# Will this change to a Trainium2 kernel pass its check?

The kernel runs 3 model parts in a row (loftr, citri, dsdec) on the 8 cores of one Trainium2 chip. It is written with Tile and Bass and kept as a source tree under src/, which a build step joins into one file. The check builds it, runs it in the instruction-level simulator with the race detector on, and compares the outputs with a reference. The source before the change passes.

## The change

~~~diff
--- a/src/citri/config.py
+++ b/src/citri/config.py
@@ -4,4 +4,5 @@
 CONV_N = 139
 NEXT = slice(117, 128, 2)
 VEC = dict(taps=0, g_a=88, b_a=96, b_up=104, b_down=112, b_sq=120, b_ex=121, ls=129)
+ORDER = (0, 4, 1, 5, 2, 6, 3, 7)
 
--- a/src/citri/conv.py
+++ b/src/citri/conv.py
@@ -1,4 +1,4 @@
-from src.citri.config import CONV_N, FIRST, OWN_IN, OWN_OUT, TAPS
+from src.citri.config import CONV_N, FIRST, ORDER, OWN_IN, OWN_OUT, TAPS
 from src.common.ops import OP, spread
 from src.common.gemm import product
 BANKS = (0, 1, 7)
@@ -10,24 +10,25 @@
     return n._replace(pool=n.pool + len(blocks))
 def edges(k, n):
     nc, a = k.nc, k.a
-    for engine, sem, first, m, e in ((nc.vector, k.dve, 128, 5, 2), (nc.gpsimd, k.pool, 122, 6, 3)):
-        engine.wait_ge(k.act, n.act)
-        engine.wait_ge(k.dve, n.dve)
-        engine.tensor_scalar(a.y0c[:, :, first:first + m], a.y0c[:, :, first:first + m], a.edge[:, e:e + 1], None, OP.mult).then_inc(sem, 1)
+    early, late = (128, 5, 2), (122, 6, 3)
+    for engine, sem, h, (first, m, e) in ((nc.gpsimd, k.pool, 0, early), (nc.gpsimd, k.pool, 0, late), (nc.vector, k.dve, 1, early), (nc.gpsimd, k.pool, 1, late)):
+        cols = a.y0c[:, 2 * h:2 * h + 2, first:first + m]
+        engine.wait_ge(*((k.act, n.act) if h else (k.dve, n.dve)))
+        engine.tensor_scalar(cols, cols, a.edge[:, e:e + 1], None, OP.mult).then_inc(sem, 1)
     at = 0
     for first, m in (*OWN_IN, (150, 32)):
         nc.gpsimd.tensor_copy(a.y0o[:, :, at:at + m], a.y0c[:, :, first:first + m]).then_inc(k.pool, 1)
         at += m
-    return n._replace(dve=n.dve + 1, pool=n.pool + 4)
-def run(k, n):
+    ready = (((k.pool, n.pool + 2),), ((k.pool, n.pool + 3), (k.dve, n.dve + 1)))
+    return n._replace(dve=n.dve + 1, pool=n.pool + 6), ready
+def run(k, n, ready):
     nc, a = k.nc, k.a
-    nc.tensor.wait_ge(k.act, n.act)
-    nc.tensor.wait_ge(k.dve, n.dve)
-    nc.tensor.wait_ge(k.pool, n.pool - 3)
-    for b in range(8):
-        out = a.f32(BANKS[b // 3])[:, (b % 3) * CONV_N:(b % 3 + 1) * CONV_N]
+    for s, b in enumerate(ORDER):
+        for sem, value in ready[s // 4] if s % 4 == 0 else ():
+            nc.tensor.wait_ge(sem, value)
+        out = a.f32(BANKS[s // 3])[:, (s % 3) * CONV_N:(s % 3 + 1) * CONV_N]
         ins = product(k, out, ((a.diag[:, b, j, :], a.y0c[:, b % 4, FIRST + j:FIRST + j + CONV_N]) for j in range(TAPS)))
-        if b in (2, 5, 7):
+        if s in (2, 5, 7):
             ins.then_inc(k.pe, 1)
     return n._replace(pe=n.pe + 3)
 def parts(a, i):
--- a/src/citri/norm.py
+++ b/src/citri/norm.py
@@ -1,5 +1,5 @@
 from src.citri import conv
-from src.citri.config import VEC
+from src.citri.config import ORDER, VEC
 from src.common import consts, norms
 def run(k, n, pe):
     nc, a = k.nc, k.a
@@ -18,9 +18,10 @@
                      [(a.c2[:, s, :], a.c2q[:, s, :], 2 * i + 2) for i, s in enumerate(spans)])
     n = norms.deviation(k, n, a.ones10[:], 3, 128, [(a.c2q[:, b, :], n.act - 2 + b // 3) for b in range(8)], a.eps[:, 1:2], a.rs3[:])
     consts.warm(k, 6, 18)
-    return norms.scale(k, n, a.c2, a.rs3[:], a.h3, 128, a.vc2[:, VEC["g_a"]:VEC["g_a"] + 8])
+    return norms.scale(k, n, a.c2, a.rs3[:], a.h3, 128, a.vc2, [VEC["g_a"] + b for b in ORDER])
 def bias(k, n):
     k.nc.vector.wait_ge(k.act, n.act)
-    k.nc.vector.tensor_copy(k.a.h3[:, :, 128:129], k.a.vc2[:, VEC["b_a"]:VEC["b_a"] + 8].unsqueeze(2)).then_inc(k.dve, 1)
+    bias = k.a.vc2[:, VEC["b_a"]:VEC["b_a"] + 8].rearrange("p (h q) -> p q h", h=2)
+    k.nc.vector.tensor_copy(k.a.h3[:, :, 128].rearrange("p (q h) -> p q h", h=2), bias).then_inc(k.dve, 1)
     return n._replace(dve=n.dve + 1)
 
--- a/src/citri/up.py
+++ b/src/citri/up.py
@@ -1,4 +1,4 @@
-from src.citri.config import VEC
+from src.citri.config import ORDER, VEC
 from src.citri.pair import HALF
 from src.citri.plan import WUP
 from src.common import stream
@@ -13,8 +13,8 @@
         out = a.f32(o % 4)
         if o >= 4 or not own:
             nc.tensor.wait_ge(k.act, n.act + o - 3)
-        ready = [[(k.dve, n.dve - 7 + i), stream.landed(k, WUP + i // 4)] if own and o == 0 else [] for i in range(8)]
-        product(k, out[:, 0:width], ((block(a.wup, i, o), x[:, i, 0:width], *ready[i]) for i in range(8))).then_inc(k.pe, 1)
+        ready = [[(k.dve, n.dve - 7 + i), stream.landed(k, WUP + b // 4)] if own and o == 0 else [] for i, b in enumerate(ORDER)]
+        product(k, out[:, 0:width], ((block(a.wup, b, o), x[:, i, 0:width], *ready[i]) for i, b in enumerate(ORDER))).then_inc(k.pe, 1)
         if own:
             at = VEC["b_up"] + o
             nc.vector.wait_ge(k.pe, n.pe + o + 1)
--- a/src/common/norms.py
+++ b/src/common/norms.py
@@ -25,11 +25,10 @@
     nc.scalar.wait_ge(k.act, n.act + 1)
     nc.scalar.activation(out=rstd, in_=rstd, func=AF.Exp, scale=-0.5).then_inc(k.act, 1)
     return n._replace(pe=n.pe + 1, act=n.act + 2)
-def scale(k, n, c, rstd, out, width, gain):
+def scale(k, n, c, rstd, out, width, vectors, gains):
     nc = k.nc
     nc.vector.wait_ge(k.act, n.act)
-    blocks = c.shape[1]
-    for b in range(blocks):
-        nc.vector.scalar_tensor_tensor(out[:, b, 0:width], c[:, b, :], gain[:, b:b + 1], rstd, OP.mult, OP.mult).then_inc(k.dve, 1)
-    return n._replace(dve=n.dve + blocks)
+    for b, g in enumerate(gains):
+        nc.vector.scalar_tensor_tensor(out[:, b, 0:width], c[:, b, :], vectors[:, g:g + 1], rstd, OP.mult, OP.mult).then_inc(k.dve, 1)
+    return n._replace(dve=n.dve + len(gains))
 
--- a/src/loftr/mlp.py
+++ b/src/loftr/mlp.py
@@ -20,7 +20,7 @@
                      [(a.c1[:, 2 * h:2 * h + 2, :], a.c1q[:, 2 * h:2 * h + 2, :], h + 1) for h in range(2)])
     n = norms.deviation(k, n, a.ones5[:], 0, NP, [(a.c1q[:, b, :], n.act - 1 + b // 2) for b in range(4)], a.eps[:, 0:1], a.rs2[:])
     consts.warm(k, 1, 16)
-    return norms.scale(k, n, a.c1, a.rs2[:], a.h2, NP, a.vc1[:, VEC["g_m"]:VEC["g_m"] + 4])
+    return norms.scale(k, n, a.c1, a.rs2[:], a.h2, NP, a.vc1, [VEC["g_m"] + b for b in range(4)])
 def bias(k, n):
     k.nc.vector.wait_ge(k.act, n.act)
     k.nc.vector.tensor_copy(k.a.h2[:, :, NP:NP + 1], k.a.vc1[:, VEC["b_m"]:VEC["b_m"] + 4].unsqueeze(2)).then_inc(k.dve, 1)
@@ -49,11 +49,10 @@
         ins = product(k, out, ((block(a.wmdown, i, o), a.hid1[:, i, :], *[(k.act, n.act - 7 + i)] * (o == 0)) for i in range(8)), start=False, shared=True)
         if o % 2:
             ins.then_inc(k.pe, 1)
-    nc.vector.wait_ge(k.pe, n.pe + 1)
-    nc.scalar.wait_ge(k.pe, n.pe + 2)
     for o in range(4):
         src = a.f32(5 + o // 2)[:, (o % 2) * NP:(o % 2) * NP + NP]
         bias = a.vc1[:, VEC["b_mdown"] + o:VEC["b_mdown"] + o + 1]
+        (nc.vector, nc.scalar)[o // 2].wait_ge(k.pe, n.pe + o // 2 + 1)
         if o < 2:
             nc.vector.tensor_scalar(a.y0c[:, o, :], src, bias, None, OP.add).then_inc(k.dve, 1)
         else:
--- a/src/schedule.py
+++ b/src/schedule.py
@@ -54,9 +54,9 @@
         n = mlp.down(k, n)
         stream.run(k, plan1.WMUP, load.weights(k, "w_mup", "w_mdown"))
         stream.run(k, plan2.WUP, load2.second(k, o.pe))
-        n = conv.edges(k, n)
+        n, ready = conv.edges(k, n)
         load3.latent(k)
-        n = c = conv.run(k, n)
+        n = c = conv.run(k, n, ready)
         n = r = out.turn(k, n)
         n = vectors.blank(k, n)
         n = norm2.run(k, n, c.pe)
~~~

## Review

The change splits the edge multiplies of y0c into halves, reorders the convolution blocks by ORDER and permutes the later gains, biases and weights. What does the schedule place before and after conv.edges, and which counters does it hand to norm2.run and the later steps?

~~~text
$ cat -n src/schedule.py | sed -n '1,80p'
1	from src.citri import conv, down, gate, pair, up
2	from src.citri import load as load2
3	from src.citri import norm as norm2
4	from src.citri import out as out2
5	from src.citri import plan as plan2
6	from src.common import consts, rows, stream
7	from src.common.kernel import START
8	from src.common.sections import close, section, solo
9	from src.dsdec import cache, context, final, latent, scores, vectors, weights
10	from src.dsdec import down as down3
11	from src.dsdec import load as load3
12	from src.dsdec import mlp as mlp3
13	from src.dsdec import oproj as oproj3
14	from src.dsdec import plan as plan3
15	from src.dsdec import query as query3
16	from src.loftr import kv, load, mlp, norm, oproj, out, query, state
17	from src.loftr import plan as plan1
18	def first(k):
19	    with section(k, "state", "01234567", plan1.STATE, ("state", 4, k.a.ssend[:])):
20	        load.start(k)
21	        n = consts.fixed(k, START)
22	        k.nc.tensor.wait_ge(k.dve, 1)
23	        consts.warm(k, 3, 60)
24	        n, ready = norm.run(k, n)
25	        n = p = kv.project(k, n, ready)
26	        consts.warm(k, 5, 12)
27	        n = kv.counts(k, n)
28	        n = kv.activate(k, n, p.pe)
29	        n = kv.state(k, n, k.mark.state)
30	        n = query.project(k, n)
31	        n = load2.taps(k, n)
32	        n = load2.columns(k, n)
33	        n = load.columns(k, n)
34	        n = consts.means(k, n)
35	        n = state.blank(k, n)
36	        consts.warm(k, 3, 24)
37	        close(k, n, "state")
38	    return n
39	def second(k, n):
40	    a = k.a
41	    with section(k, "dense", "01234567", plan1.DENSE + plan2.DENSE,
42	                 ("h3", 1, a.h3[:]), ("y0r", 1, a.y0r[:])):
43	        stream.behind(k, 1)
44	        n = vectors.columns(k, n)
45	        n = mlp.bias(k, n)
46	        n = norm2.bias(k, n)
47	        n = conv.diagonals(k, n, range(8))
48	        n = state.total(k, n)
49	        n = query.mix(k, n)
50	        n = o = oproj.run(k, n)
51	        n = mlp.norm(k, n)
52	        n = mlp.up(k, n)
53	        n = vectors.turn(k, n)
54	        n = mlp.down(k, n)
55	        stream.run(k, plan1.WMUP, load.weights(k, "w_mup", "w_mdown"))
56	        stream.run(k, plan2.WUP, load2.second(k, o.pe))
57	        n = conv.edges(k, n)
58	        load3.latent(k)
59	        n = c = conv.run(k, n)
60	        n = r = out.turn(k, n)
61	        n = vectors.blank(k, n)
62	        n = norm2.run(k, n, c.pe)
63	        k.nc.vector.wait_ge(k.dve, n.dve)
64	        k.nc.vector.nop().then_inc(k.mark.h3, 1)
65	        n = up.run(k, n, True)
66	        n = out.copy(k, n, r.pe)
67	        k.nc.vector.wait_ge(k.dve, n.dve)
68	        k.nc.vector.nop().then_inc(k.mark.y0r, 1)
69	        stream.run(k, plan3.WQ, load3.second(k))
70	        close(k, n, "dense")
71	    k.tc.no_sync_barrier()
72	    return n
73	def half(k, n):
74	    a = k.a
75	    pair.norm(k)
76	    with solo(k, "rows0", k.y0[:, :], a.y0r[:]):
77	        rows.send(k, out.places(k, k.y0), k.far.y0, k.sent.y0)
78	        k.nc.gpsimd.nop().then_inc(k.mark.rows0, 1)
79	    k.tc.no_sync_barrier()
80	    with section(k, "pair", "01234567", plan2.PAIR):
~~~

The schedule shows conv.edges at line 57, load3.latent before conv.run, then out.turn, vectors.blank, norm2.run, and h3 marked at line 64. What in mlp.down writes y0c, on which engines, and which act, dve and pool counts does it return to conv.edges?

~~~text
$ cat -n src/loftr/mlp.py | sed -n '1,70p'
1	from src.common import consts, norms, stream
2	from src.common.ops import AF, OP
3	from src.loftr.config import NP, VEC
4	from src.loftr.plan import WMDOWN, WMUP
5	from src.common.gemm import block, product
6	def norm(k, n):
7	    nc, a = k.nc, k.a
8	    half = [a.f32(5 + h)[:, 0:2 * NP].rearrange("p (b c) -> p b c", b=2) for h in range(2)]
9	    nc.vector.wait_ge(k.pe, n.pe - 1)
10	    nc.vector.tensor_copy(a.x1b[:, 0:2, :], half[0]).then_inc(k.dve, 1)
11	    nc.scalar.wait_ge(k.pe, n.pe)
12	    nc.scalar.copy(a.x1b[:, 2:4, :], half[1]).then_inc(k.act, 1)
13	    n = n._replace(act=n.act + 1, dve=n.dve + 1)
14	    consts.warm(k, 1, 6)
15	    nc.tensor.wait_ge(k.act, n.act)
16	    nc.tensor.wait_ge(k.dve, n.dve)
17	    n = norms.mean(k, n, a.ones5[:], 7, NP, [a.x1b[:, b, :] for b in range(4)], a.mu1[:])
18	    consts.warm(k, 1, 16)
19	    n = norms.center(k, n, [(half[h], a.c1[:, 2 * h:2 * h + 2, :], a.mu1[:], 2) for h in range(2)],
20	                     [(a.c1[:, 2 * h:2 * h + 2, :], a.c1q[:, 2 * h:2 * h + 2, :], h + 1) for h in range(2)])
21	    n = norms.deviation(k, n, a.ones5[:], 0, NP, [(a.c1q[:, b, :], n.act - 1 + b // 2) for b in range(4)], a.eps[:, 0:1], a.rs2[:])
22	    consts.warm(k, 1, 16)
23	    return norms.scale(k, n, a.c1, a.rs2[:], a.h2, NP, a.vc1[:, VEC["g_m"]:VEC["g_m"] + 4])
24	def bias(k, n):
25	    k.nc.vector.wait_ge(k.act, n.act)
26	    k.nc.vector.tensor_copy(k.a.h2[:, :, NP:NP + 1], k.a.vc1[:, VEC["b_m"]:VEC["b_m"] + 4].unsqueeze(2)).then_inc(k.dve, 1)
27	    return n._replace(dve=n.dve + 1)
28	def up(k, n):
29	    nc, a = k.nc, k.a
30	    stream.wait(nc.tensor, k, WMUP)
31	    for o in range(8):
32	        out = a.f32(1 + o % 4)
33	        if o >= 4:
34	            nc.tensor.wait_ge(k.act, n.act + o - 3)
35	        product(k, out[:, 0:NP + 1], ((block(a.wmup, i, o), a.h2[:, i, :], *[(k.dve, n.dve - 3 + i)] * (o == 0)) for i in range(4))).then_inc(k.pe, 1)
36	        at = VEC["b_mup"] + o
37	        nc.vector.wait_ge(k.pe, n.pe + o + 1)
38	        nc.vector.tensor_tensor(a.gb1[:, o:o + 1], out[:, NP:NP + 1], a.vc1[:, at:at + 1], OP.add).then_inc(k.dve, 1)
39	        nc.scalar.wait_ge(k.dve, n.dve + o + 1)
40	        nc.scalar.activation(out=a.hid1[:, o, :], in_=out[:, 0:NP], func=AF.Gelu_apprx_tanh, bias=a.gb1[:, o:o + 1]).then_inc(k.act, 1)
41	    return n._replace(pe=n.pe + 8, act=n.act + 8, dve=n.dve + 8)
42	def down(k, n):
43	    nc, a = k.nc, k.a
44	    stream.wait(nc.tensor, k, WMDOWN)
45	    nc.scalar.preload_act_table_set("natural_log_exp_and_others")
46	    for o in range(4):
47	        at = (o % 2) * NP
48	        out = a.f32(5 + o // 2)[:, at:at + NP]
49	        ins = product(k, out, ((block(a.wmdown, i, o), a.hid1[:, i, :], *[(k.act, n.act - 7 + i)] * (o == 0)) for i in range(8)), start=False, shared=True)
50	        if o % 2:
51	            ins.then_inc(k.pe, 1)
52	    nc.vector.wait_ge(k.pe, n.pe + 1)
53	    nc.scalar.wait_ge(k.pe, n.pe + 2)
54	    for o in range(4):
55	        src = a.f32(5 + o // 2)[:, (o % 2) * NP:(o % 2) * NP + NP]
56	        bias = a.vc1[:, VEC["b_mdown"] + o:VEC["b_mdown"] + o + 1]
57	        if o < 2:
58	            nc.vector.tensor_scalar(a.y0c[:, o, :], src, bias, None, OP.add).then_inc(k.dve, 1)
59	        else:
60	            nc.scalar.activation(out=a.y0c[:, o, :], in_=src, func=AF.Identity, bias=bias).then_inc(k.act, 1)
61	    return n._replace(pe=n.pe + 2, act=n.act + 2, dve=n.dve + 2)
~~~

In the unchanged conv.py, which blocks and columns of y0c does run read, what writes a.diag and in what order, and how do later parts of the file index the block axis of the banks?

~~~text
$ cat -n src/citri/conv.py | sed -n '1,60p'
1	from src.citri.config import CONV_N, FIRST, OWN_IN, OWN_OUT, TAPS
2	from src.common.ops import OP, spread
3	from src.common.gemm import product
4	BANKS = (0, 1, 7)
5	def diagonals(k, n, blocks):
6	    for b in blocks:
7	        taps = k.a.vc2[:, 0:88].rearrange("p (j b) -> p j b", b=8)[:, :, b]
8	        k.nc.gpsimd.affine_select(out=k.a.diag[:, b], in_=spread(taps, 2, 128), compare_op=OP.is_equal, fill=0.0, base=0,
9	                                  pattern=[[0, TAPS], [-1, 128]], channel_multiplier=1).then_inc(k.pool, 1)
10	    return n._replace(pool=n.pool + len(blocks))
11	def edges(k, n):
12	    nc, a = k.nc, k.a
13	    for engine, sem, first, m, e in ((nc.vector, k.dve, 128, 5, 2), (nc.gpsimd, k.pool, 122, 6, 3)):
14	        engine.wait_ge(k.act, n.act)
15	        engine.wait_ge(k.dve, n.dve)
16	        engine.tensor_scalar(a.y0c[:, :, first:first + m], a.y0c[:, :, first:first + m], a.edge[:, e:e + 1], None, OP.mult).then_inc(sem, 1)
17	    at = 0
18	    for first, m in (*OWN_IN, (150, 32)):
19	        nc.gpsimd.tensor_copy(a.y0o[:, :, at:at + m], a.y0c[:, :, first:first + m]).then_inc(k.pool, 1)
20	        at += m
21	    return n._replace(dve=n.dve + 1, pool=n.pool + 4)
22	def run(k, n):
23	    nc, a = k.nc, k.a
24	    nc.tensor.wait_ge(k.act, n.act)
25	    nc.tensor.wait_ge(k.dve, n.dve)
26	    nc.tensor.wait_ge(k.pool, n.pool - 3)
27	    for b in range(8):
28	        out = a.f32(BANKS[b // 3])[:, (b % 3) * CONV_N:(b % 3 + 1) * CONV_N]
29	        ins = product(k, out, ((a.diag[:, b, j, :], a.y0c[:, b % 4, FIRST + j:FIRST + j + CONV_N]) for j in range(TAPS)))
30	        if b in (2, 5, 7):
31	            ins.then_inc(k.pe, 1)
32	    return n._replace(pe=n.pe + 3)
33	def parts(a, i):
34	    out, at, m = [], 0, (3, 3, 2)[i]
35	    bank = a.f32(BANKS[i])[:, 0:m * CONV_N].rearrange("p (b c) -> p b c", b=m)
36	    for first, n in OWN_OUT:
37	        out.append((bank[:, :, first:first + n], slice(3 * i, 3 * i + m), slice(at, at + n), m))
38	        at += n
39	    return out
~~~

The permuted block order changes what c2 and h3 hold per block; y0c and wup keep their layout and are indexed in that order. Which lines of src/ touch h3 or similar names, c2, vc2, wup, y0c, y0o or call norms.scale?

~~~text
$ grep -rnE '\bh3|\bc2\b|c2q|vc2|wup\b|y0c|y0o|norms\.scale|\.diag\b' src
src/citri/down.py:27:        bias = a.vc2[:, VEC["b_down"] + o:VEC["b_down"] + o + 1]
src/citri/norm.py:17:    n = norms.center(k, n, [(src, a.c2[:, b, c], a.mu2[:, c], m) for i in range(3) for src, b, c, m in conv.parts(a, i)],
src/citri/norm.py:18:                     [(a.c2[:, s, :], a.c2q[:, s, :], 2 * i + 2) for i, s in enumerate(spans)])
src/citri/norm.py:19:    n = norms.deviation(k, n, a.ones10[:], 3, 128, [(a.c2q[:, b, :], n.act - 2 + b // 3) for b in range(8)], a.eps[:, 1:2], a.rs3[:])
src/citri/norm.py:21:    return norms.scale(k, n, a.c2, a.rs3[:], a.h3, 128, a.vc2[:, VEC["g_a"]:VEC["g_a"] + 8])
src/citri/norm.py:24:    k.nc.vector.tensor_copy(k.a.h3[:, :, 128:129], k.a.vc2[:, VEC["b_a"]:VEC["b_a"] + 8].unsqueeze(2)).then_inc(k.dve, 1)
src/citri/gate.py:9:    nc.gpsimd.tensor_copy(a.e2s[:, 48:72].rearrange("p (b c) -> p b c", b=4), a.y0o[:, :, NEXT]).then_inc(mark, 1)
src/citri/gate.py:27:    nc.scalar.activation(out=a.sqb[:], in_=a.sq[:, 0:1], func=AF.Relu, scale=1 / 1024, bias=a.vc2[:, VEC["b_sq"]:VEC["b_sq"] + 1]).then_inc(k.act, 1)
src/citri/gate.py:34:    nc.vector.tensor_tensor(a.gl[:, 1, :], a.f32(1)[:, 0:8], a.vc2[:, VEC["b_ex"]:VEC["b_ex"] + 8], OP.add).then_inc(k.dve, 1)
src/citri/plan.py:3:    "ones10 vc2 diag wup wdown wsq wex vr3 vc3 csb cs turn ub mu2 c2 c2q rs3 gb2 hid2 wq3 wkv wuk lat0 lat1 lat2 lat3 lat4 lat5 rot qs "
src/citri/plan.py:7:    "ident gb2 h3p hidp psend wup wdown wgate wupg wuk wukT lat0 lat1 lat2 latT "
src/citri/plan.py:10:    "ones5 ident y0o vc2 hid2 precv wdown yT ysum ysb wsq lat3 lat4 lat5 latT "
src/citri/conv.py:7:        taps = k.a.vc2[:, 0:88].rearrange("p (j b) -> p j b", b=8)[:, :, b]
src/citri/conv.py:8:        k.nc.gpsimd.affine_select(out=k.a.diag[:, b], in_=spread(taps, 2, 128), compare_op=OP.is_equal, fill=0.0, base=0,
src/citri/conv.py:16:        engine.tensor_scalar(a.y0c[:, :, first:first + m], a.y0c[:, :, first:first + m], a.edge[:, e:e + 1], None, OP.mult).then_inc(sem, 1)
src/citri/conv.py:19:        nc.gpsimd.tensor_copy(a.y0o[:, :, at:at + m], a.y0c[:, :, first:first + m]).then_inc(k.pool, 1)
src/citri/conv.py:29:        ins = product(k, out, ((a.diag[:, b, j, :], a.y0c[:, b % 4, FIRST + j:FIRST + j + CONV_N]) for j in range(TAPS)))
src/citri/up.py:9:    x, hid, width = (a.h3, a.hid2, 129) if own else (a.h3p, a.hidp, 128)
src/citri/up.py:11:        nc.tensor.wait_ge(k.pair.h3, HALF)
src/citri/up.py:17:        product(k, out[:, 0:width], ((block(a.wup, i, o), x[:, i, 0:width], *ready[i]) for i in range(8))).then_inc(k.pe, 1)
src/citri/up.py:21:            nc.vector.tensor_tensor(a.gb2[:, o:o + 1], out[:, 128:129], a.vc2[:, at:at + 1], OP.add).then_inc(k.dve, 1)
src/citri/load.py:5:    return [*((a.wup[:, 4 * i:4 * i + 4, :], up[:, 4 * i:4 * i + 4, :], ()) for i in range(2)), (a.wdown[:], down, ((k.pe, o),)),
src/citri/load.py:13:    return consts.turn(k, n, k.a.vr2, 88, 7, k.a.vc2[:, 0:88])
src/citri/load.py:16:    n = consts.turn(k, n, k.a.vr2b, 49, 2, k.a.vc2[:, 88:137])
src/citri/load.py:18:    k.nc.scalar.mul(k.a.gl[:, 0, :], k.a.vc2[:, 129:137], 0.5).then_inc(k.act, 1)
src/citri/out.py:8:    pool.tensor_tensor(a.y1T[:, 0:4, :], a.y1T[:, 0:4, :], a.y0o[:, :, 0:128], OP.add).then_inc(k.pool, 1)
src/citri/out.py:13:        k.nc.vector.scalar_tensor_tensor(a.y1T[:, b, :], a.yT[:, b, :], a.gl[:, 2, b:b + 1], a.y0o[:, b % 4, 0:128], OP.mult, OP.add).then_inc(k.dve, 1)
src/citri/pair.py:5:    with solo(k, "pair", k.a.h3[:], k.a.h3p[:]):
src/citri/pair.py:6:        exchange.to_partner(k, ((k.mark.h3, 1),), k.a.h3p[:], k.a.h3[:], k.pair.h3, k.pair.credit)
src/schedule.py:42:                 ("h3", 1, a.h3[:]), ("y0r", 1, a.y0r[:])):
src/schedule.py:64:        k.nc.vector.nop().then_inc(k.mark.h3, 1)
src/common/arena.py:16:    ("vr1", [8, 128], BF), ("vr1b", [20, 128], BF), ("vc1", [128, 28], F32), ("vr2", [88, 128], BF), ("vr2b", [57, 128], BF), ("vc2", [128, 145], F32),
src/common/arena.py:27:KEEP = [("y0c", [128, 4, 182], BF), ("y0o", [128, 4, 160], BF), ("y0r", [128, 2, 512], BF)]
src/common/arena.py:29:    ("ub", [128, 8, 128], BF), ("c2", [128, 8, 128], BF), ("c2q", [128, 8, 128], BF), ("mu2", [128, 128], F32), ("rs3", [128, 128], F32),
src/common/arena.py:30:    ("h3", [128, 8, 129], BF), ("gb2", [128, 8], F32), ("h3p", [128, 8, 129], BF),
src/common/arena.py:54:W3 = [("wup", [128, 8, 1024], BF)]
src/common/kernel.py:10:MARKS = "state gate kvs qs mixs os hid3 pair y0 rows0 y0r h3 parts rows1 y1 out0 out1 out2 out3"
src/common/kernel.py:23:        self.pair = sems("pair", "credit h3 parts", fresh=True)
src/loftr/mlp.py:23:    return norms.scale(k, n, a.c1, a.rs2[:], a.h2, NP, a.vc1[:, VEC["g_m"]:VEC["g_m"] + 4])
src/loftr/mlp.py:58:            nc.vector.tensor_scalar(a.y0c[:, o, :], src, bias, None, OP.add).then_inc(k.dve, 1)
(45 lines in all)
~~~

In mlp.down, the y0c writers are vector for blocks 0-1 and scalar for 2-3, conv uses banks 0, 1 and 7, and the grep was cut at 40 of 45. Open hazards: banks 0 and 1 losing the act wait, a.edge read by gpsimd, pool counts of later readers, landed order of wup, and scale callers. What waits does norm.py hold?

~~~text
$ cat -n src/citri/norm.py | sed -n '1,26p'
1	from src.citri import conv
2	from src.citri.config import VEC
3	from src.common import consts, norms
4	def run(k, n, pe):
5	    nc, a = k.nc, k.a
6	    for i, (engine, copy, sem) in enumerate(((nc.scalar, nc.scalar.copy, k.act), (nc.vector, nc.vector.tensor_copy, k.dve), (nc.scalar, nc.scalar.copy, k.act))):
7	        engine.wait_ge(k.pe, pe - 2 + i)
8	        for src, b, c, m in conv.parts(a, i):
9	            copy(a.ub[:, b, c], src).then_inc(sem, 1)
10	    n = n._replace(act=n.act + 4, dve=n.dve + 2)
11	    consts.warm(k, 2, 8)
12	    nc.tensor.wait_ge(k.act, n.act)
13	    nc.tensor.wait_ge(k.dve, n.dve)
14	    n = norms.mean(k, n, a.ones10[:], 2, 128, [a.ub[:, b, :] for b in range(8)], a.mu2[:])
15	    consts.warm(k, 6, 24)
16	    spans = (slice(0, 3), slice(3, 6), slice(6, 8))
17	    n = norms.center(k, n, [(src, a.c2[:, b, c], a.mu2[:, c], m) for i in range(3) for src, b, c, m in conv.parts(a, i)],
18	                     [(a.c2[:, s, :], a.c2q[:, s, :], 2 * i + 2) for i, s in enumerate(spans)])
19	    n = norms.deviation(k, n, a.ones10[:], 3, 128, [(a.c2q[:, b, :], n.act - 2 + b // 3) for b in range(8)], a.eps[:, 1:2], a.rs3[:])
20	    consts.warm(k, 6, 18)
21	    return norms.scale(k, n, a.c2, a.rs3[:], a.h3, 128, a.vc2[:, VEC["g_a"]:VEC["g_a"] + 8])
22	def bias(k, n):
23	    k.nc.vector.wait_ge(k.act, n.act)
24	    k.nc.vector.tensor_copy(k.a.h3[:, :, 128:129], k.a.vc2[:, VEC["b_a"]:VEC["b_a"] + 8].unsqueeze(2)).then_inc(k.dve, 1)
25	    return n._replace(dve=n.dve + 1)
~~~

Five grep lines were cut and the edge tile, the column constants and the pool counter remain unread. Which lines of src/ use y0c outside citri, a.edge, k.pool, OWN_IN or FIRST, and which call scale?

~~~text
$ grep -rnE 'loftr.*y0c|"edge"|a\.edge|OWN_IN =|FIRST\b.*=|FIRST, |n\.pool|\.scale\(|def landed|def turn|y0c\[|wait_ge\(k\.pool|OWN_OUT =|y0o\[' src
src/citri/norm.py:21:    return norms.scale(k, n, a.c2, a.rs3[:], a.h3, 128, a.vc2[:, VEC["g_a"]:VEC["g_a"] + 8])
src/citri/config.py:2:OWN_IN, OWN_OUT = ((6, 116), (133, 12)), ((0, 116), (127, 12))
src/citri/config.py:3:FIRST = 1
src/citri/gate.py:8:    nc.gpsimd.wait_ge(k.pool, n.pool)
src/citri/gate.py:9:    nc.gpsimd.tensor_copy(a.e2s[:, 48:72].rearrange("p (b c) -> p b c", b=4), a.y0o[:, :, NEXT]).then_inc(mark, 1)
src/citri/conv.py:1:from src.citri.config import CONV_N, FIRST, OWN_IN, OWN_OUT, TAPS
src/citri/conv.py:10:    return n._replace(pool=n.pool + len(blocks))
src/citri/conv.py:16:        engine.tensor_scalar(a.y0c[:, :, first:first + m], a.y0c[:, :, first:first + m], a.edge[:, e:e + 1], None, OP.mult).then_inc(sem, 1)
src/citri/conv.py:19:        nc.gpsimd.tensor_copy(a.y0o[:, :, at:at + m], a.y0c[:, :, first:first + m]).then_inc(k.pool, 1)
src/citri/conv.py:21:    return n._replace(dve=n.dve + 1, pool=n.pool + 4)
src/citri/conv.py:26:    nc.tensor.wait_ge(k.pool, n.pool - 3)
src/citri/conv.py:29:        ins = product(k, out, ((a.diag[:, b, j, :], a.y0c[:, b % 4, FIRST + j:FIRST + j + CONV_N]) for j in range(TAPS)))
src/citri/out.py:7:    pool.wait_ge(k.pool, n.pool + 4)
src/citri/out.py:8:    pool.tensor_tensor(a.y1T[:, 0:4, :], a.y1T[:, 0:4, :], a.y0o[:, :, 0:128], OP.add).then_inc(k.pool, 1)
src/citri/out.py:9:    return n._replace(pool=n.pool + 5)
src/citri/out.py:13:        k.nc.vector.scalar_tensor_tensor(a.y1T[:, b, :], a.yT[:, b, :], a.gl[:, 2, b:b + 1], a.y0o[:, b % 4, 0:128], OP.mult, OP.add).then_inc(k.dve, 1)
src/citri/out.py:15:def turn(k, n, pool, dve):
src/common/arena.py:15:    ("e0", [128, 182], BF), ("edge", [128, 4], F32), ("eps", [128, 4], F32), ("brow", [128, 4, 512], BF),
src/common/sections.py:8:    for engine, sem, count in ((k.nc.tensor, k.pe, n.pe), (k.nc.scalar, k.act, n.act), (k.nc.vector, k.dve, n.dve), (k.nc.gpsimd, k.pool, n.pool)):
src/common/stream.py:10:def landed(k, i):
src/common/rows.py:18:def landed(k, every, far, count, own, mark):
src/common/consts.py:15:    nc.gpsimd.wait_ge(k.pool, n.pool + 1)
src/common/consts.py:17:    return n._replace(dve=n.dve + 8, pool=n.pool + 2)
src/common/consts.py:34:    engine.dma_start(out=k.a.edge[:], in_=masks[bass.ds(pid, 1), :, :].rearrange("o p f -> (o p) f")).then_inc(k.small.edge, 16)
src/common/consts.py:41:def turn(k, n, rows, count, bank, out):
src/common/transposes.py:1:def turn(k, bank, pieces):
src/loftr/norm.py:44:    nc.tensor.wait_ge(k.pool, 2)
src/loftr/kv.py:16:        k.nc.vector.tensor_copy(k.a.vv[:m, t, :, 64:65], k.a.edge[:m, t:t + 1].unsqueeze(1).broadcast_to([m, 4, 1])).then_inc(k.dve, 1)
src/loftr/kv.py:31:        mask = a.edge[:m, t:t + 1]
src/loftr/mlp.py:23:    return norms.scale(k, n, a.c1, a.rs2[:], a.h2, NP, a.vc1[:, VEC["g_m"]:VEC["g_m"] + 4])
src/loftr/mlp.py:58:            nc.vector.tensor_scalar(a.y0c[:, o, :], src, bias, None, OP.add).then_inc(k.dve, 1)
src/loftr/mlp.py:60:            nc.scalar.activation(out=a.y0c[:, o, :], in_=src, func=AF.Identity, bias=bias).then_inc(k.act, 1)
src/loftr/state.py:7:    return n._replace(pool=n.pool + 2)
src/loftr/out.py:2:def turn(k, n):
src/loftr/out.py:4:    nc.tensor.wait_ge(k.pool, n.pool)
src/loftr/out.py:6:        transposes.turn(k, 4 + t, ((a.y0o[:, b, t * 128:t * 128 + m], b * 128) for b in range(4))).then_inc(k.pe, 1)
src/dsdec/final.py:6:    return n._replace(pool=n.pool + 1)
src/dsdec/vectors.py:13:def turn(k, n):
src/dsdec/vectors.py:17:        nc.gpsimd.wait_ge(k.pool, n.pool + i + 1)
src/dsdec/vectors.py:23:    nc.vector.wait_ge(k.pool, n.pool + 3)
(44 lines in all)
~~~

The changed up.py asks for the second half of wup as its second operand. How does stream place its semaphores, what does landed return, and on what does the issue of a later load wait?

~~~text
$ cat -n src/common/stream.py | sed -n '1,70p'
1	from src.common.kernel import RING
2	def run(k, first, loads):
3	    sp = k.nc.sync
4	    for i, (out, src, credits) in enumerate(loads, first):
5	        if i >= RING:
6	            sp.wait_ge(k.ring[i % RING], 16 * (i // RING))
7	        for sem, value in credits:
8	            sp.wait_ge(sem, value)
9	        sp.dma_start(out=out, in_=src).then_inc(k.ring[i % RING], 16)
10	def landed(k, i):
11	    return k.ring[i % RING], 16 * (i // RING + 1)
12	def wait(engine, k, i):
13	    engine.wait_ge(*landed(k, i))
14	def release(k):
15	    k.tc.no_sync_barrier()
16	    k.nc.gpsimd.nop().then_inc(k.go, 1)
17	    k.tc.no_sync_barrier()
18	def behind(k, i):
19	    k.nc.sync.wait_ge(k.go, i)
~~~

The ring sends WUP and WUP+1 with fixed thresholds, OWN_IN spans columns 6-121 and 133-144 so no copy meets columns 122-132, and loftr/out.py line 4 waits for the returned pool count. Which banks and engines does vectors.turn use just before mlp.down, and how do its pool waits count?

~~~text
$ cat -n src/dsdec/vectors.py | sed -n '1,40p'
1	from src.common import consts
2	from src.common.ops import OP
3	def vectors(k):
4	    a, ins, sp = k.a, k.ins, k.nc.sync
5	    consts.rows(sp, k.small.dsdec, a.vr3, [ins["dsdec_g_a"], ins["dsdec_g_m"]])
6	    sp.dma_start(out=a.gc[:], in_=ins["dsdec_g_c"].rearrange("(o c) -> o c", o=1).broadcast_to([6, 512])).then_inc(k.small.dsdec, 16)
7	    for i, name in enumerate(("dsdec_cos", "dsdec_sin")):
8	        for h in range(2):
9	            sp.dma_start(out=a.csb[32 * h:32 * h + 32, i:i + 1], in_=ins[name].rearrange("o c -> c o")).then_inc(k.small.dsdec, 16)
10	def columns(k, n):
11	    k.nc.tensor.wait_ge(k.small.dsdec, 112)
12	    return consts.turn(k, n, k.a.vr3, 32, 7, k.a.vc3[:])
13	def turn(k, n):
14	    nc, a = k.nc, k.a
15	    nc.gpsimd.memset(a.turn[:], 0.0).then_inc(k.pool, 1)
16	    for i, (base, fill) in enumerate(((-32, 1.0), (32, -1.0))):
17	        nc.gpsimd.wait_ge(k.pool, n.pool + i + 1)
18	        nc.gpsimd.affine_select(out=a.turn[:], in_=a.turn[:], compare_op=OP.not_equal, fill=fill, base=base, pattern=[[1, 64]],
19	                                channel_multiplier=-1).then_inc(k.pool, 1)
20	    nc.vector.wait_ge(k.small.dsdec, 112)
21	    nc.vector.tensor_copy(a.cs[:], a.csb[:]).then_inc(k.dve, 1)
22	    nc.vector.wait_ge(k.dve, n.dve + 1)
23	    nc.vector.wait_ge(k.pool, n.pool + 3)
24	    nc.vector.tensor_scalar(a.turn[:], a.turn[:], a.cs[:, 1:2], None, OP.mult).then_inc(k.dve, 1)
25	    nc.vector.wait_ge(k.dve, n.dve + 2)
26	    nc.vector.scalar_tensor_tensor(a.turn[:], a.ident[0:64, 0:64], a.cs[:, 0:1], a.turn[:], OP.mult, OP.add).then_inc(k.dve, 1)
27	    return n._replace(dve=n.dve + 3, pool=n.pool + 3)
28	def blank(k, n):
29	    a = k.a
30	    for t in (a.qs[:], a.qpad[:]):
31	        k.nc.gpsimd.memset(t, 0.0).then_inc(k.pool, 1)
32	    k.nc.vector.memset(a.whose[:], 0.0).then_inc(k.dve, 1)
33	    k.nc.vector.wait_ge(k.dve, n.dve + 1)
34	    for t in range(2):
35	        for i in range(3):
36	            k.nc.vector.memset(a.whose[32 * i:32 * i + 32, t, 3 * t + i:3 * t + i + 1], 1.0).then_inc(k.dve, 1)
37	    return n._replace(dve=n.dve + 7, pool=n.pool + 2)
38	def pads(k, n):
39	    for t in (k.a.wgate, k.a.wupg):
40	        k.nc.gpsimd.memset(t[:, :, 352:384], 0.0).then_inc(k.pool, 1)
~~~

In consts.py stand the helpers turn, warm and means and the load of edge. Which bank and which engine does consts.turn use, and where does warm write?

~~~text
$ cat -n src/common/consts.py | sed -n '1,60p'
1	import math
2	import concourse.bass as bass
3	import numpy as np
4	from src.common import transposes
5	from src.common.ops import AF, OP
6	from src.loftr.config import EPS, EPS_MIX, ROWS, SMALL
7	def fixed(k, n):
8	    nc, a = k.nc, k.a
9	    for t, v in ((a.ones5[:], 1 / 512), (a.brow[:], 0.0), (a.e0[:], 0.0)):
10	        nc.vector.memset(t, v).then_inc(k.dve, 1)
11	    nc.vector.wait_ge(k.dve, n.dve + 3)
12	    for t, v in ((a.e0[0:1, :], 1.0), *((a.eps[:, i:i + 1], v) for i, v in enumerate((EPS, EPS_MIX, EPS_MIX * SMALL, math.log(SMALL))))):
13	        nc.vector.memset(t, v).then_inc(k.dve, 1)
14	    nc.gpsimd.memset(a.ident[:], 0.0).then_inc(k.pool, 1)
15	    nc.gpsimd.wait_ge(k.pool, n.pool + 1)
16	    nc.gpsimd.affine_select(out=a.ident[:], in_=a.ident[:], compare_op=OP.not_equal, fill=1.0, base=0, pattern=[[-1, 128]], channel_multiplier=1).then_inc(k.pool, 1)
17	    return n._replace(dve=n.dve + 8, pool=n.pool + 2)
18	def means(k, n):
19	    for t, v in ((k.a.ones10[:], 1 / 1024), (k.a.ones11[:], 1 / 2048)):
20	        k.nc.vector.memset(t, v).then_inc(k.dve, 1)
21	    return n._replace(dve=n.dve + 2)
22	def warm(k, bank, count):
23	    for i in range(count):
24	        k.nc.tensor.matmul(k.a.f32(bank)[:, 0:128], k.a.ones5[:], k.a.ones5[:], start=True, stop=True)
25	def edges(k, engine, pid):
26	    table = np.ones((8, 128, 4), np.float32)
27	    own = np.zeros(256, np.float32)
28	    for first, count, before, after in ROWS:
29	        own[first + before:first + count - after] = 1
30	    table[:, :, 0], table[:, :, 1] = own[:128], own[128:]
31	    table[0, :, 2] = 0
32	    table[7, :, 3] = 0
33	    masks = k.nc.inline_tensor(table, name="masks")
34	    engine.dma_start(out=k.a.edge[:], in_=masks[bass.ds(pid, 1), :, :].rearrange("o p f -> (o p) f")).then_inc(k.small.edge, 16)
35	def rows(engine, sem, tile, vectors):
36	    at = 0
37	    for v in vectors:
38	        flat = v.rearrange("(r c) -> r c", c=128) if len(v.shape) == 1 else v.rearrange("j (b c) -> (j b) c", c=128)
39	        engine.dma_start(out=tile[at:at + flat.shape[0], :], in_=flat).then_inc(sem, 16)
40	        at += flat.shape[0]
41	def turn(k, n, rows, count, bank, out):
42	    nc, a = k.nc, k.a
43	    transposes.turn(k, bank, ((rows[0:count, :], 0),)).then_inc(k.pe, 1)
44	    nc.scalar.wait_ge(k.pe, n.pe + 1)
45	    nc.scalar.activation(out=out, in_=a.bf(bank)[:, 0:count], func=AF.Copy).then_inc(k.act, 1)
46	    return n._replace(pe=n.pe + 1, act=n.act + 1)
~~~

The new bias copy splits the strided view of column 128 of h3 by rearrange. Which library lines define rearrange?

~~~text
$ grep -rnE 'def rearrange|def __getitem__|def unsqueeze' lib/concourse
(library or docs, not printed)
~~~

vectors.turn uses no PSUM bank, consts.turn uses the bank it is handed with scalar, and rearrange lies in lib/concourse/ap.pyi line 88 as a bare signature. The first grep was cut before any line of dsdec, the second within dsdec. Which lines call norms.scale, import norms, or wait for the edge mask?

~~~text
$ grep -rnE 'norms\.scale|import .*norms|small\.edge|conv\.(edges|run)|\bscale\(k|a\.y0c|b_a|up\.run|RING =|WUP\b.*=|def f32' src
src/citri/norm.py:3:from src.common import consts, norms
src/citri/norm.py:21:    return norms.scale(k, n, a.c2, a.rs3[:], a.h3, 128, a.vc2[:, VEC["g_a"]:VEC["g_a"] + 8])
src/citri/norm.py:24:    k.nc.vector.tensor_copy(k.a.h3[:, :, 128:129], k.a.vc2[:, VEC["b_a"]:VEC["b_a"] + 8].unsqueeze(2)).then_inc(k.dve, 1)
src/citri/config.py:6:VEC = dict(taps=0, g_a=88, b_a=96, b_up=104, b_down=112, b_sq=120, b_ex=121, ls=129)
src/citri/plan.py:1:WUP, WDOWN, WSQ, WEX = 4, 6, 7, 8
src/citri/conv.py:16:        engine.tensor_scalar(a.y0c[:, :, first:first + m], a.y0c[:, :, first:first + m], a.edge[:, e:e + 1], None, OP.mult).then_inc(sem, 1)
src/citri/conv.py:19:        nc.gpsimd.tensor_copy(a.y0o[:, :, at:at + m], a.y0c[:, :, first:first + m]).then_inc(k.pool, 1)
src/citri/conv.py:29:        ins = product(k, out, ((a.diag[:, b, j, :], a.y0c[:, b % 4, FIRST + j:FIRST + j + CONV_N]) for j in range(TAPS)))
src/citri/up.py:16:        ready = [[(k.dve, n.dve - 7 + i), stream.landed(k, WUP + i // 4)] if own and o == 0 else [] for i in range(8)]
src/citri/load.py:9:    consts.rows(k.nc.sync, k.small.citri, k.a.vr2b, [k.ins["citri_" + v] for v in ("g_a0", "b_a0", "b_up0", "b_down0", "b_sq0", "b_ex0", "ls0")])
src/schedule.py:57:        n = conv.edges(k, n)
src/schedule.py:59:        n = c = conv.run(k, n)
src/schedule.py:65:        n = up.run(k, n, True)
src/schedule.py:84:        n = up.run(k, n, False)
src/common/arena.py:101:    def f32(self, i):
src/common/consts.py:34:    engine.dma_start(out=k.a.edge[:], in_=masks[bass.ds(pid, 1), :, :].rearrange("o p f -> (o p) f")).then_inc(k.small.edge, 16)
src/common/norms.py:28:def scale(k, n, c, rstd, out, width, gain):
src/common/kernel.py:7:RING = 8
src/loftr/norm.py:5:G, S = VEC["g_a"], VEC["b_a"]
src/loftr/config.py:5:VEC = dict(g_a=0, b_a=4, g_m=8, b_m=12, b_mup=16, b_mdown=24)
src/loftr/kv.py:14:    k.nc.vector.wait_ge(k.small.edge, 16)
src/loftr/kv.py:26:    nc.scalar.wait_ge(k.small.edge, 16)
src/loftr/mlp.py:1:from src.common import consts, norms, stream
src/loftr/mlp.py:23:    return norms.scale(k, n, a.c1, a.rs2[:], a.h2, NP, a.vc1[:, VEC["g_m"]:VEC["g_m"] + 4])
src/loftr/mlp.py:58:            nc.vector.tensor_scalar(a.y0c[:, o, :], src, bias, None, OP.add).then_inc(k.dve, 1)
src/loftr/mlp.py:60:            nc.scalar.activation(out=a.y0c[:, o, :], in_=src, func=AF.Identity, bias=bias).then_inc(k.act, 1)
src/loftr/load.py:18:    consts.rows(act, k.small.gains, a.vr1, [ins["loftr_g_a"], ins["loftr_b_a"]])
src/dsdec/plan.py:1:WQ, WUK, LAT, ROT, WGATE, WUV, WO, WUP, WDOWN = 9, 10, 11, 17, 18, 19, 23, 24, 25
~~~

The permuted operands of up.py and the convolution pass through product. How does gemm.product place its waits, its start and stop flags and its final increment, and does block index the block by its second argument?

~~~text
$ cat -n src/common/gemm.py | sed -n '1,40p'
1	def product(k, out, pieces, start=True, stop=True, shared=False):
2	    pieces = list(pieces)
3	    for i, (w, x, *waits) in enumerate(pieces):
4	        for sem, value in waits:
5	            k.nc.tensor.wait_ge(sem, value)
6	        ins = k.nc.tensor.matmul(out, w, x, start=start and i == 0, stop=stop and i == len(pieces) - 1, skip_group_check=shared)
7	    return ins
8	def block(w, i, o, size=128):
9	    return w[:, i, o * size:o * size + size]
~~~

The complete grep shows two norms.scale callers, both rewritten, and kv.py line 14 has vector wait for the edge mask; gemm.py issues each operand's waits before its matmul and raises no count between operands. The library's strided rearrange and load3.latent remained unread. What does the check report for the changed kernel?

## Verdict

1. The change splits the edge masks of y0c by block pairs, convolves in the order 0,4,1,5,2,6,3,7 and keeps that order in c2, h3, gains, bias and wup operands.
2. Formerly PE waited for act, dve and pool before all blocks. Now the first four positions wait only for pool+2. gpsimd reaches it after dve n.dve, which covers vector's writes of blocks 0-1 (mlp.py 58). ORDER's first four entries modulo 4 are 0,0,1,1. Positions 4-7 wait for pool+3 and dve+1, whose writers wait for scalar's act (line 60).
3. Banks: the first four positions write banks 0 and 1. Bank 1's readers in mlp.up end before down's act waits (line 49); bank 0's deviation ends before scale and up's dve waits. vectors.turn uses no bank.
4. Masks cover columns 122-127 and 128-132; copies read 6-121, 133-144 and 150-181. Disjoint. Vector's edge wait (kv.py 14) reaches gpsimd through dve.
5. Counts: three masks plus three copies on gpsimd give pool+6; vector adds one. out.turn waits for that total.
6. Values: bias position 2q+h takes bias block 4h+q, equal to ORDER; h3p arrives in the same order and up permutes wup for both halves.
7. wup: PE now waits for load 5 second; product raises no count between operands, so no new cycle appears.
8. Open: the library's strided rearrange and load3.latent were not read; both likely harmless. The weightiest risk, step 2, comes out ordered.

Forecast: passes.

## The check

~~~text
tile_stack_loftr_citri_dsdec.py: 49 modules, 1549 lines
Relative error of output 0 in the simulator: 2.717e-03
Relative error of output 1 in the simulator: 3.251e-03
Relative error of output 2 in the simulator: 4.535e-03
1 passed
~~~

## What the pass rests on

The check passed with relative errors of 2.717e-03, 3.251e-03 and 4.535e-03, which answers the question of the verdict: the changed kernel is sound in this run. The second entry of ready in conv.edges pairs pool+3 with dve+1, and the vector mask of blocks 2-3 raises only dve. Does the race detector report that mask against the convolution when the dve pair is removed?

The pair (k.dve, n.dve + 1) in ready makes PE wait for vector's mask of y0c blocks 2-3, columns 128-132, before positions 4-7 read columns 1 to 149 of those blocks. The pool+3 wait does not cover it: gpsimd waited for n.dve and n.act, both raised by mlp.down, and never for vector's mask. Without the pair nothing in the lines read orders vector's write before PE's read, so the race detector should report a data race on y0c, although vector likely finishes first in simulated time.

~~~diff
--- a/src/citri/conv.py
+++ b/src/citri/conv.py
@@ -19,7 +19,7 @@
     for first, m in (*OWN_IN, (150, 32)):
         nc.gpsimd.tensor_copy(a.y0o[:, :, at:at + m], a.y0c[:, :, first:first + m]).then_inc(k.pool, 1)
         at += m
-    ready = (((k.pool, n.pool + 2),), ((k.pool, n.pool + 3), (k.dve, n.dve + 1)))
+    ready = (((k.pool, n.pool + 2),), ((k.pool, n.pool + 3),))
     return n._replace(dve=n.dve + 1, pool=n.pool + 6), ready
 def run(k, n, ready):
     nc, a = k.nc, k.a
~~~

Data race: the build should succeed, and the simulator should stop with a RaceCondition on y0c between vector's tensor_scalar in conv.edges and PE's matmul in conv.run on blocks 2 or 3.

~~~text
tile_stack_loftr_citri_dsdec.py: 49 modules, 1549 lines
E   concourse.bass_interp.WorkerRaceCondition: Worker process crashed during simulation: 1 (exit code 1), 2 (exit code 1), 3 (exit code 1), 4 (exit code 1), 5 (exit code 1), 6 (exit code 1), 7 (exit code 1), 8 (exit code 1)
E   Worker 1 raised bass_rust.RaceCondition: Single-core race (core 0)
E   READ(timed_kernel/y0c_168) without proper synchronization with prior op WRITE(timed_kernel/y0c_168) which is DVE instruction #59, but this READ is only synchronized with DVE instructions through #58.
E   Prior Instruction I-929 : DVE TensorScalarPtr wait:S[at_act]>=44 out=[dt.bfloat16@timed_kernel/y0c_168_set+492:[[728, 128], [182, 2], [1, 5]]] in=[dt.bfloat16@timed_kernel/y0c_168_set+492:[[728, 128], [182, 2], [1, 5]], dt.float32@timed_kernel/edge_99_set+2:[[4, 128], [1, 1]]] op0=AluOpType.mult reverse0=False op1=AluOpType.bypass reverse1=False apply_transpose=False is_tensor_scalar_addr=False is_scalar_tensor_tensor=False is_tensor_tensor_scan=False negate_second_output=False  update:S[at_dve]++1 layer=timed_kernel
E   Current Instruction I-982 :  PE Matmult wait:S[at_pool]>=18 out=[dt.float32@bank1_set+139:[[512, 128], [1, 139]]] in=[dt.bfloat16@timed_kernel/y0c_168_set+365:[[728, 128], [1, 139]], dt.bfloat16@timed_kernel/diag_222_set+2816:[[11264, 128], [1, 128]]] start_tensor_calc=True stop_tensor_calc=False tile_size=(128, 128) tile_position=(0, 0)  layer=timed_kernel
E   Prior WRITE AP: PhysicalAccessPattern(ap=[[728, 128], [182, 2], [1, 5]], offset=492, dtype=dt.bfloat16, dynamic_ap_info=None, memref='timed_kernel/y0c_168', memsetref='timed_kernel/y0c_168_set', shape_register=None, bass_ap=None)
E   Current READ AP: PhysicalAccessPattern(ap=[[728, 128], [1, 139]], offset=365, dtype=dt.bfloat16, dynamic_ap_info=None, memref='timed_kernel/y0c_168', memsetref='timed_kernel/y0c_168_set', shape_register=None, bass_ap=None)
E   Shadow view of prior WRITE:511
E   Shadow view of current READ:577
E   Prior Instruction Traceback:
E     File "test_sim_stack_loftr_citri_dsdec.py", line 1161, in test_tile_stack_loftr_citri_dsdec
E       _rtest()
E     File "test_sim_stack_loftr_citri_dsdec.py", line 867, in test_tile_stack_loftr_citri_dsdec
E       _ret = tile_stack_loftr_citri_dsdec_kernel(tc, ins, outs)
E     File "src/main.py:9, in tile_stack_loftr_citri_dsdec_kernel
E       schedule__run(common_kernel__Kernel(tc, ins, outs))
E     File "src/schedule.py:154, in schedule__run
E       n = schedule__second(k, n)
E     File "src/schedule.py:57, in schedule__second
E       n, ready = citri_conv__edges(k, n)
E     File "src/citri/conv.py:17, in citri_conv__edges
E       engine.tensor_scalar(cols, cols, a.edge[:, e:e + 1], None, common_ops__OP.mult).then_inc(sem, 1)
E   Current Instruction Traceback:
E     File "test_sim_stack_loftr_citri_dsdec.py", line 1161, in test_tile_stack_loftr_citri_dsdec
E       _rtest()
E     File "test_sim_stack_loftr_citri_dsdec.py", line 867, in test_tile_stack_loftr_citri_dsdec
E       _ret = tile_stack_loftr_citri_dsdec_kernel(tc, ins, outs)
E     File "src/main.py:9, in tile_stack_loftr_citri_dsdec_kernel
E       schedule__run(common_kernel__Kernel(tc, ins, outs))
E     File "src/schedule.py:154, in schedule__run
E       n = schedule__second(k, n)
E     File "src/schedule.py:59, in schedule__second
E       n = c = citri_conv__run(k, n, ready)
E     File "src/citri/conv.py:30, in citri_conv__run
E       ins = common_gemm__product(k, out, ((a.diag[:, b, j, :], a.y0c[:, b % 4, citri_config__FIRST + j:citri_config__FIRST + j + citri_config__CONV_N]) for j in range(citri_config__TAPS)))
E     File "src/common/gemm.py:6, in common_gemm__product
E       ins = k.nc.tensor.matmul(out, w, x, start=start and i == 0, stop=stop and i == len(pieces) - 1, skip_group_check=shared)
E   caused by RuntimeError: in instruction I-982: OpDebugInfo(OpDebugInfoData { op_name: None, tensorizer_id: None, filename: Some("tile_stack_loftr_citri_dsdec.py"), lineno: Some(170), bass_funcname: Some("common_gemm__product"), kernel_name: Some("test_tile_stack_loftr_citri_dsdec:timed_kernel"), 
E   (The other workers' errors are in this exception's `raised`, and on stderr.)
1 failed
~~~

## Why

In src/citri/conv.py, edges masks y0c in halves, and run has PE wait for each half separately. Before y0c blocks 0-1 PE waits for pool n.pool+2 (n as edges receives it), after both gpsimd masks of that half. Before blocks 2-3 it waits for pool n.pool+3 and dve n.dve+1, because gpsimd masks columns 122-127 there and vector columns 128-132. With the dve pair removed, the check failed with a RaceCondition: PE's matmul I-982 read y0c while synchronized with DVE only through #58, and vector's mask was #59. That run isolates this one wait; the other waits and the permuted operands were not tested separately. In the source before the change and in the version that passed, PE waited for both engines' masks before reading blocks 2-3; without the wait for vector's, the check failed.

Read before the verdict: src/schedule.py:1-80, src/loftr/mlp.py:1-70, src/citri/conv.py:1-60, src/citri/norm.py:1-26, src/common/stream.py:1-70, src/dsdec/vectors.py:1-40, src/common/consts.py:1-60, src/common/gemm.py:1-40.
